# Will this change to a Trainium2 kernel pass its check?

The kernel runs 3 model parts in a row (lintf, moonenc, read2) on the 8 cores of one Trainium2 chip. It is written with Tile and Bass and kept as a source tree under src/, which a build step joins into one file. The check builds it, runs it in the instruction-level simulator with the race detector on, and compares the outputs with a reference. The source before the change passes.

## The change

~~~diff
--- a/src/lintf/mlp.py
+++ b/src/lintf/mlp.py
@@ -1,6 +1,7 @@
 from concourse import mybir
-from src.common import exchange, pipe, ready, stream, warm
+from src.common import exchange, pipe, ready, stream
 from src.lintf import config as C
+from src.read2 import table
 ACTF = mybir.ActivationFunctionType
 def up(e):
     pe, w = e.pe, e.sb("w_mup")
@@ -27,7 +28,7 @@
         eng = e.act if n else e.dve
         eng.wait_ge(e.sem("m_dn"), d + 1)
         (eng.copy(out, src) if n else eng.tensor_copy(out, src)).then_inc(e.sem(f"m_y{n}"), 1)
-def run(e, early, late, n):
+def run(e, early, late, n, units):
     s, sb = e.sem, e.sb
     done = {
         (s("m_up"), 4): [sb("h2T_a0")[:]],
@@ -47,8 +48,8 @@
             n = stream.feed(e, done, late, n)
             up(e)
             down(e)
-            warm.claim(e, done, 4)
-            warm.fill(e, 4, 8, last=True)
+            table.claim(e, done, *units, banks=[4, 5, 6, 7])
+            table.flips(e, *units, banks=[4, 5, 6, 7])
         for k in (0, 1):
             exchange.scatter(cc, sb(f"yr{k}")[:], sb(f"yT{k}")[:], "R p S c t -> S p R c t", slot=k)
     return n
--- a/src/moonenc/layer.py
+++ b/src/moonenc/layer.py
@@ -44,7 +44,7 @@
             warm.fill(e, 2, 8, last=True)
         exchange.scatter(cc, sb("m_mix_r")[:], sb("m_mixT")[:], "R p (S t) -> S p R t", block=True)
     return n
-def block(e, layer, x_name, loads, n, mid, units):
+def block(e, layer, x_name, loads, late, n, mid, units):
     s, sb, x, last = e.sem, e.sb, e.sb(x_name), layer == C.LAYERS - 1
     out = sb("m_y") if last else sb("m_x")
     got = sb("r_x") if last else sb("m_qkvT")
@@ -68,6 +68,8 @@
         with e.tc.tile_critical(name="moon_block", done=done):
             e.sp.wait_ge(s("b_o"), 1)
             n = stream.feed(e, done, loads, n)
+            e.sp.wait_ge(s("b_up"), 3)
+            n = stream.feed(e, done, late, n)
             mlp.project(e, x[:, 0:416])
             table.claim(e, done, *mid, banks=[6, 7], act_only=True)
             table.flips_on_act(e, mid[0], 0, mid[1], banks=[6, 7])
--- a/src/schedule.py
+++ b/src/schedule.py
@@ -18,15 +18,15 @@
         n = stream.section(e, lintf.residual(ins), n, "load_residual")
         n = front.run(e, [*lintf.middle(ins), *table[:2]], n)
         consts.table(e)
-        n = project.run(e, [*lintf.late(ins), *moonenc.small(ins)], n, (0, 5))
-        n = mlp.run(e, [*moonenc.up(ins, 0), *moonenc.bias(ins), *table[2:5]], [*moonenc.qkv(ins, 0), *table[5:6]], n)
+        n = project.run(e, [*lintf.late(ins), *moonenc.small(ins), *table[2:4]], n, (0, 5))
+        n = mlp.run(e, [*moonenc.up(ins, 0), *moonenc.bias(ins), *table[4:7]], [*moonenc.qkv(ins, 0), *table[7:8]], n, (5, 5))
         consts.pad(e)
-        handover.run(e, (5, 7))
+        handover.run(e, (10, 3))
         consts.moon(e)
-        n = layer.attention(e, [*moonenc.out(ins, 0), *moonenc.down(ins, 0), *table[6:10], *moonenc.qkv(ins, 1)], n, (12, 2))
-        n = layer.block(e, 0, "y0", [*moonenc.out(ins, 1), *read2.gains(ins), *table[10:12]], n, (14, 3), (17, 8))
-        n = layer.attention(e, [*moonenc.up(ins, 1), *moonenc.down(ins, 1)], n, (25, 0))
-        n = layer.block(e, 1, "m_x", [*read2.gate(ins), *read2.down(ins)], n, (25, 3), (28, 2))
+        n = layer.attention(e, [*moonenc.out(ins, 0), *moonenc.down(ins, 0), *moonenc.qkv(ins, 1)], n, (13, 2))
+        n = layer.block(e, 0, "y0", [*moonenc.out(ins, 1), *read2.gains(ins), *table[8:10]], moonenc.up(ins, 1), n, (15, 3), (18, 2))
+        n = layer.attention(e, [*moonenc.down(ins, 1), *table[10:12]], n, (20, 3))
+        n = layer.block(e, 1, "m_x", [*read2.gate(ins), *read2.down(ins)], [], n, (23, 3), (26, 4))
         read2_run.before(e)
         read2_run.after(e, rows, outs)
         nc.sync.dma_start(outs[2][:, :], e.sb("r_out")[:])
~~~

## Review

The diff moves moonenc.up(ins, 1) into a second feed in block of src/moonenc/layer.py, behind a wait for b_up at 3. This look at lines 1 to 80 of that file asks who increments b_up, in what order the engines run within block, and how attention and block hand over to each other.

~~~text
$ cat -n src/moonenc/layer.py | sed -n '1,80p'
1	from concourse import mybir
2	from src.common import evac, exchange, ready, stream, warm
3	from src.moonenc import attend, config as C, mlp, norm, qkv
4	from src.read2 import table
5	ACTF = mybir.ActivationFunctionType
6	def attention(e, loads, n, units):
7	    s, sb, tiles = e.sem, e.sb, C.TILES
8	    done = {
9	        (s("a_v"), 2): [], (s("a_s"), 2 * tiles): [],
10	        (s("a_max"), 3 * tiles): [e.pairs[0][:], sb("m_max")[:]],
11	        (s("a_sT"), tiles): [sb("m_qkvT")[:], sb("m_negm")[:]],
12	        (s("a_p"), tiles): [e.pairs[1][:], e.pairs[2][:]],
13	        (s("a_mix"), tiles): [sb("m_vaug")[:], *(sb(f"m_pT{k}")[:] for k in range(3))],
14	        (s("a_mixn"), 4): [sb("m_inv")[:]],
15	        (s("a_mix_tp"), 2): [sb("m_mixn")[:]],
16	        (s("a_mixT0"), 1): [sb("m_mixT")[:], e.pairs[3][:]], (s("a_mixT1"), 1): [sb("m_mixT")[:], e.pairs[3][:]],
17	        (s("a_spare"), 1): [sb("spare")[:], sb("power")[:]],
18	    }
19	    ready.touch(e, e.pe, "ident", banks=range(8))
20	    with exchange.meet(e, [sb("m_mix_r")]) as cc:
21	        with e.tc.tile_critical(name="moon_attend", done=done):
22	            e.sp.wait_ge(s("a_s"), 1)
23	            n = stream.feed(e, done, loads, n)
24	            warm.claim(e, done, 2)
25	            attend.rowmax(e, 0)
26	            attend.values(e)
27	            for j in range(tiles):
28	                if j + 1 < tiles:
29	                    attend.rowmax(e, j + 1)
30	                attend.weights(e, j)
31	                if j == 5:
32	                    attend.divide(e, 0)
33	                if j > 0:
34	                    attend.mix(e, j - 1)
35	            attend.turn(e, 0)
36	            attend.mix(e, 5)
37	            attend.divide(e, 1)
38	            warm.fill(e, 2, 3)
39	            attend.turn(e, 1)
40	            evac.table(e, ACTF.Gelu_apprx_tanh).then_inc(s("a_spare"), 1)
41	            if units[1]:
42	                table.claim(e, done, *units, banks=[0, 1])
43	                table.flips(e, *units, banks=[0, 1])
44	            warm.fill(e, 2, 8, last=True)
45	        exchange.scatter(cc, sb("m_mix_r")[:], sb("m_mixT")[:], "R p (S t) -> S p R t", block=True)
46	    return n
47	def block(e, layer, x_name, loads, n, mid, units):
48	    s, sb, x, last = e.sem, e.sb, e.sb(x_name), layer == C.LAYERS - 1
49	    out = sb("m_y") if last else sb("m_x")
50	    got = sb("r_x") if last else sb("m_qkvT")
51	    chain = 8 if last else 15
52	    done = {
53	        (s("b_o"), 1): [sb("m_mix_r")[:], sb("mw_o")[:]],
54	        (s("b_ln"), chain): [x[:], sb("m_st")[:], sb("m_mv")[:], sb("m_n")[:], sb("m_gm")[:], e.pairs[0][:]],
55	        (s("b_xb"), 1): [sb("m_bdown")[:]],
56	        (s("b_up"), 3): [sb("mw_up")[:], sb("m_h2T")[:]],
57	        (s("b_hid"), 3): [e.pairs[1][:], e.pairs[2][:]],
58	        (s("b_dn"), 1): [sb("m_hid")[:], sb("mw_down")[:]],
59	        (s("b_y"), 1): [sb("m_xb")[:], sb("m_x")[:], out[:], e.pairs[2][:]],
60	    }
61	    done[(s("b_spare"), 1)] = [sb("spare")[:], sb("power")[:]]
62	    if not last:
63	        done[(s("b_ln"), chain)] += [sb("m_x")[:], sb("m_ga")[:]]
64	        qkv.claim(e, done)
65	    ready.touch(e, e.pe, "mw_o", "mw_up", "mw_down", banks=range(8))
66	    ready.touch(e, e.dve, x_name, "m_gm")
67	    with exchange.meet(e, [got], sems=2) as cc:
68	        with e.tc.tile_critical(name="moon_block", done=done):
69	            e.sp.wait_ge(s("b_o"), 1)
70	            n = stream.feed(e, done, loads, n)
71	            mlp.project(e, x[:, 0:416])
72	            table.claim(e, done, *mid, banks=[6, 7], act_only=True)
73	            table.flips_on_act(e, mid[0], 0, mid[1], banks=[6, 7])
74	            norm.to_features(e, sb("m_x")[:], sb("m_h2T")[:104], sb("m_gm")[:, layer, :], 1, s("b_ln"), 1)
75	            mlp.carry(e, layer)
76	            warm.claim(e, done, 4)
77	            warm.fill(e, 4, 4)
78	            mlp.up(e)
79	            mlp.down(e, out[:])
80	            if not last:
~~~

Lines 47 to 80 of layer.py showed b_up listed at 3 for mw_up and m_h2T, and mlp.up on the engines after the feed; the incrementer was not in those lines, and attention is closed by exchange.scatter. The file went on past line 80. This look asks what block does after mlp.down when the layer is not the last.

~~~text
$ cat -n src/moonenc/layer.py | sed -n '80,100p'
80	            if not last:
81	                warm.fill(e, 4, 10)
82	            if not last:
83	                norm.to_features(e, sb("m_x")[:], sb("m_hT")[:], sb("m_ga")[:, layer + 1, :], 1, s("b_ln"), 8)
84	                qkv.project(e, s("b_ln"), 15)
85	                qkv.rotate(e)
86	                qkv.flip(e)
87	            evac.table(e, ACTF.Exp).then_inc(s("b_spare"), 1)
88	            if units[1]:
89	                table.claim(e, done, *units, banks=[0, 1])
90	                table.flips(e, *units, banks=[0, 1])
91	            warm.fill(e, 4, 14 if last else 8, last=True)
92	        if last:
93	            for k, (lo, width) in enumerate(((0, 416), (416, 160))):
94	                exchange.gather(cc, got[:, lo : lo + width], out[0:16, 0:width], "R a f -> S (R a) f", slot=k)
95	        else:
96	            qkv.send(cc, e)
97	    return n
~~~

Lines 69 and 70 of layer.py showed stream.feed behind a wait of the sp engine for b_o. The changed block calls it twice with the same done table, once behind b_up at 3. This look asks how feed in src/common/stream.py counts loads, which semaphore they raise, and what it writes into done.

~~~text
$ cat -n src/common/stream.py | sed -n '1,60p'
1	RING = 16
2	def feed(e, done, loads, first, queue=None):
3	    for k, (name, src, *view) in enumerate(loads, first):
4	        sem, dst = e.sem(f"ring{k % RING}"), e.sb(name)
5	        assert (sem, 16) not in done, f"{name}: more than {RING} loads in a section"
6	        done[(sem, 16)] = [dst[:]]
7	        (queue or e.sp).dma_start(view[0](dst) if view else dst[:], src).then_inc(sem, 16)
8	    return first + len(loads)
9	def section(e, loads, first, label, queue=None):
10	    done = {}
11	    with e.tc.tile_critical(name=label, done=done):
12	        return feed(e, done, loads, first, queue)
~~~

Lines 3 to 8 of stream.py showed that load k raises ring k mod 16 by 16, that done takes the destination tile, and that an assertion allows each ring once per section. Line 64 of layer.py calls qkv.claim before mlp.up, and lines 84 to 96 call project, rotate, flip and send after it. This look asks which tiles and semaphores those use in src/moonenc/qkv.py.

~~~text
$ cat -n src/moonenc/qkv.py | sed -n '1,70p'
1	from concourse import mybir
2	from src.common import exchange, pipe
3	from src.common.arena import BF
4	from src.moonenc import config as C
5	ALU = mybir.AluOpType
6	def project(e, chain, n):
7	    e.pe.wait_ge(chain, n)
8	    for k, bank in enumerate((4, 5, 3)):
9	        last = pipe.accumulate(e.pe, e.bank(bank, [96, 416]), [(e.sb("m_hT")[:, c, :], e.sb("mw_qkv")[:, c, k, :]) for c in range(C.KC)])
10	        if k:
11	            last.then_inc(e.sem("q_ps"), 1)
12	def rotate(e):
13	    v, s, rot, qk = e.dve, e.sem("q_rot"), e.sb("m_rot"), e.sb("m_qk")
14	    ps = e.bank(4, [96, 1024]).rearrange("p (n f) -> p n f", n=2)[:, :, 0:416].rearrange("p n (h d) -> p n h d", h=8)
15	    x = [ps[:, :, :, k : C.ROT : 2] for k in (0, 1)]
16	    cos, sin = (e.sb(n)[:].unsqueeze(1).unsqueeze(1).to_broadcast([96, 2, 8, 16]) for n in ("m_cos", "m_sin"))
17	    v.wait_ge(e.sem("q_ps"), 1)
18	    for k, (a, t) in enumerate(((x[0], cos), (x[1], sin), (x[1], cos), (x[0], sin))):
19	        last = v.tensor_tensor(rot[:, k], a, t, ALU.mult)
20	    last.then_inc(s, 1)
21	    v.wait_ge(s, 1)
22	    v.tensor_tensor(qk[:, :, :, 0 : C.ROT : 2], rot[:, 0], rot[:, 1], ALU.subtract)
23	    v.tensor_tensor(qk[:, :, :, 1 : C.ROT : 2], rot[:, 2], rot[:, 3], ALU.add).then_inc(s, 1)
24	    e.act.wait_ge(e.sem("q_ps"), 2)
25	    e.act.copy(e.sb("m_v")[:], e.bank(3, [96, 416])).then_inc(e.sem("q_cp"), 1)
26	    e.act.wait_ge(s, 1)
27	    e.act.copy(qk[:, :, :, C.ROT :], ps[:, :, :, C.ROT :]).then_inc(e.sem("q_cp"), 1)
28	def flip(e):
29	    ident, send = e.sb("ident"), e.sb("m_send")
30	    ps = [e.bank(bank, [52, 8, 96], BF) for bank in (2, 6, 7)]
31	    src = [e.sb("m_v")[:].rearrange("p (h d) -> p h d", h=8), e.sb("m_qk")[:, 0], e.sb("m_qk")[:, 1]]
32	    for k, slot in enumerate((2, 0, 1)):
33	        e.pe.wait_ge(e.sem("q_cp"), min(k + 1, 2))
34	        if k == 1:
35	            e.pe.wait_ge(e.sem("q_rot"), 2)
36	        pipe.transposes(e.pe, [(ps[k][:, h, :], src[k][:, h, :]) for h in range(8)], ident[:]).then_inc(e.sem("q_tp"), 1)
37	        eng = e.dve if k == 1 else e.act
38	        eng.wait_ge(e.sem("q_tp"), k + 1)
39	        (eng.tensor_copy if k == 1 else eng.copy)(send[:, :, slot, :], ps[k]).then_inc(e.sem(f"q_out{k % 2}"), 1)
40	def claim(e, done):
41	    s, sb = e.sem, e.sb
42	    done[(s("q_out0"), 1)] = [e.pairs[1][:]]
43	    done[(s("q_out0"), 2)] = [sb("m_send")[:], e.pairs[3][:]]
44	    done[(s("q_out1"), 1)] = [sb("m_send")[:], e.pairs[3][:]]
45	    done[(s("q_ps"), 2)] = [sb("m_hT")[:], sb("mw_qkv")[:]]
46	    done[(s("q_rot"), 2)] = [sb("m_rot")[:], sb("m_cos")[:], sb("m_sin")[:]]
47	    done[(s("q_cp"), 2)] = [e.pairs[2][:]]
48	    done[(s("q_tp"), 3)] = [sb("m_qk")[:], sb("m_v")[:], sb("ident")[:]]
49	def send(cc, e):
50	    out = e.sb("m_qkvT")[0:52].rearrange("p n (r t) -> p n r t", r=8)
51	    exchange.scatter(cc, out, e.sb("m_send")[:], "R p S n t -> S p n R t")
~~~

Lines 7 to 11 of qkv.py, with line 84 of layer.py, showed that project waits for b_ln before it reads m_hT and mw_qkv; lines 30 to 48 use banks 2, 6 and 7, pair 3 being released by q_out0 and q_out1. The diff gives other units to several sections and adds a table.claim with banks 4 to 7 in lintf/mlp.py. This look asks which tiles, counts and banks src/read2/table.py uses.

~~~text
$ cat -n src/read2/table.py | sed -n '1,70p'
1	from src.common import pipe
2	from src.common.arena import BF
3	UNITS = 30
4	def _unit(e, q, bank):
5	    g, u = divmod(q, 5)
6	    if u < 4:
7	        k, c = 2 * g + u // 2, 2 * (u % 2)
8	        ps = e.bank(bank, [128, 2, 512], BF)
9	        blocks = [(ps[:, n, 128 * b : 128 * b + 128], e.sb(f"tab{k}")[:, b, 128 * (c + n) : 128 * (c + n) + 128]) for n in (0, 1) for b in range(4)]
10	        return blocks, [(e.sb(f"tabT{k}")[:, c : c + 2, :], ps)]
11	    ps = e.bank(bank, [64, 2, 512], BF)
12	    blocks = [(ps[:, n, 128 * b : 128 * b + 128], e.sb(f"tab{2 * g + n}")[:, b, 512:576]) for n in (0, 1) for b in range(4)]
13	    return blocks, [(e.sb(f"tabT{2 * g + n}")[0:64, 4, :], ps[:, n, :]) for n in (0, 1)]
14	def claim(e, done, first, count, banks, act_only=False):
15	    s = e.sem
16	    pieces = sorted({2 * (q // 5) + n for q in range(first, first + count) for n in ((q % 5) // 2,) * (q % 5 < 4) + (0, 1) * (q % 5 == 4)})
17	    kept = [*(e.pairs[p][:] for p in sorted({k // 2 for k in banks})), *(e.sb(f"tabT{k}")[:] for k in pieces)]
18	    if act_only:
19	        done[(s("u_ps"), count)] = [e.sb("ident")[:], *(e.sb(f"tab{k}")[:] for k in pieces)]
20	        done[(s("u_ev"), count)] = kept
21	    else:
22	        done[(s("t_ps"), count)] = [e.sb("ident")[:], *(e.sb(f"tab{k}")[:] for k in pieces)]
23	        for b in (0, 1):
24	            done[(s(f"t_ev{b}"), (count + 1 - b) // 2)] = kept
25	def flips(e, first, count, banks):
26	    s, ring = e.sem, len(banks)
27	    for k in range(count):
28	        blocks, moves = _unit(e, first + k, banks[k % ring])
29	        if k >= ring:
30	            e.pe.wait_ge(s(f"t_ev{k % 2}"), (k - ring) // 2 + 1)
31	        pipe.transposes(e.pe, blocks, e.sb("ident")[:]).then_inc(s("t_ps"), 1)
32	        eng = e.act if k % 2 else e.dve
33	        eng.wait_ge(s("t_ps"), k + 1)
34	        for out, src in moves:
35	            last = eng.copy(out, src) if k % 2 else eng.tensor_copy(out, src)
36	        last.then_inc(s(f"t_ev{k % 2}"), 1)
37	def flips_on_act(e, first, start, count, banks):
38	    s, ring = e.sem, len(banks)
39	    for k in range(start, start + count):
40	        blocks, moves = _unit(e, first + k, banks[k % ring])
41	        if k >= ring:
42	            e.pe.wait_ge(s("u_ev"), k - ring + 1)
43	        pipe.transposes(e.pe, blocks, e.sb("ident")[:]).then_inc(s("u_ps"), 1)
44	        e.act.wait_ge(s("u_ps"), k + 1)
45	        for out, src in moves:
46	            last = e.act.copy(out, src)
47	        last.then_inc(s("u_ev"), 1)
~~~

Lines 6 to 16 of table.py showed that unit q covers one piece, 2*(q//5) or the next one, and both when q % 5 is 4; by lines 29 and 30, PE waits in flips for t_ev0 or t_ev1 before a bank of the ring is used again. The diff also shifts the loads of tab and mw_up. This look asks where over the whole of src/ those tiles, b_up and the ring semaphores are set and read.

~~~text
$ grep -rnE 'mw_up|\btab\{|"tab|tabT|b_up|b_hid|"ring|mw_qkv|sem_clear|"mw_down' src
src/common/arena.py:39:    **rows(116736, ("mw_up", [128, 4, 1664], BF), ("m_bdown", [96, 2, 416], BF), ("mw_o", [52, 8, 416], BF), ("mw_down", [128, 13, 416], BF)),
src/common/arena.py:40:    "qkv": rows(149504, ("mw_qkv", [104, 4, 3, 416], BF)),
src/common/arena.py:60:    **rows(0, *((f"tab{k}", [128, 4, 576], BF) for k in range(12))),
src/common/arena.py:61:    **rows(55296, *((f"tabT{k}", [128, 5, 512], BF) for k in range(12))),
src/common/stream.py:4:        sem, dst = e.sem(f"ring{k % RING}"), e.sb(name)
src/common/consts.py:25:    with e.tc.tile_critical(name="zeros", done={(s, 12): [e.sb(f"tabT{k}")[:] for k in range(12)]}):
src/common/consts.py:27:            p.memset(e.sb(f"tabT{k}")[64:128, 4, :], 0.0).then_inc(s, 1)
src/common/sems.py:3:    "pe1": "in_qk_ps o_tp m_dn b_up s_t",
src/common/sems.py:14:    "act0": "in_hT_a o_hT1 m_gelu b_hid s_p e_out0",
src/moonenc/handover.py:14:    ready.touch(e, e.pe, "ident", "mw_qkv", banks=range(8))
src/moonenc/layer.py:56:        (s("b_up"), 3): [sb("mw_up")[:], sb("m_h2T")[:]],
src/moonenc/layer.py:57:        (s("b_hid"), 3): [e.pairs[1][:], e.pairs[2][:]],
src/moonenc/layer.py:58:        (s("b_dn"), 1): [sb("m_hid")[:], sb("mw_down")[:]],
src/moonenc/layer.py:65:    ready.touch(e, e.pe, "mw_o", "mw_up", "mw_down", banks=range(8))
src/moonenc/mlp.py:15:    w, h = e.sb("mw_up"), e.sb("m_h2T")
src/moonenc/mlp.py:21:        last.then_inc(e.sem("b_up"), 1)
src/moonenc/mlp.py:22:        e.act.wait_ge(e.sem("b_up"), k + 1)
src/moonenc/mlp.py:23:        e.act.activation(e.sb("m_hid")[:, lo:hi, :], ps, ACTF.Gelu_apprx_tanh).then_inc(e.sem("b_hid"), 1)
src/moonenc/mlp.py:25:    ps, hid, w = e.bank(5, [96, 416]), e.sb("m_hid"), e.sb("mw_down")
src/moonenc/mlp.py:28:            e.pe.wait_ge(e.sem("b_hid"), m // 5 + 1)
src/moonenc/plan.py:5:    return [("mw_qkv", ins[f"moonenc_w_{n}"][layer].rearrange("(p c) e -> p c e", c=4), lambda t, k=k: t[:, :, k, :]) for k, n in enumerate("qkv")]
src/moonenc/plan.py:10:        ("mw_up", ins["moonenc_w_up"][layer].rearrange("(p c) n -> p c n", c=4), lambda t: t[:104]),
src/moonenc/plan.py:11:        ("mw_up", ins["moonenc_b_up"][layer : layer + 1, :], lambda t: t[104:105, 3, :]),
src/moonenc/plan.py:14:    return [("mw_down", ins["moonenc_w_down"][layer].rearrange("(p m) n -> p m n", m=13))]
src/moonenc/qkv.py:9:        last = pipe.accumulate(e.pe, e.bank(bank, [96, 416]), [(e.sb("m_hT")[:, c, :], e.sb("mw_qkv")[:, c, k, :]) for c in range(C.KC)])
src/moonenc/qkv.py:45:    done[(s("q_ps"), 2)] = [sb("m_hT")[:], sb("mw_qkv")[:]]
src/read2/readout.py:13:        ps, tabT, hT = e.bank(2 * (g % 2) + n, [128, 512]), e.sb(f"tabT{2 * g + n}"), e.sb("r_hT")
src/read2/readout.py:14:        last = pipe.accumulate(e.pe, ps, [(hT[:, c, :], tabT[:, c, :]) for c in range(5)])
src/read2/readout.py:65:            rows = e.sb(f"tab{2 * g + b // 4}")[:, b % 4, C.HALF * n : C.HALF * n + C.HALF]
src/read2/readout.py:84:        (s("s_l"), n): [sb("r_hT")[:], *(sb(f"tabT{k}")[:] for k in range(12))],
src/read2/readout.py:90:        (s("s_o"), n): [sb("r_pT0")[:], sb("r_pT1")[:], *(sb(f"tab{k}")[:] for k in range(12))],
src/read2/plan.py:5:    return [(f"tab{k}", rows[:, 4 * k : 4 * k + 4, :]) for k in range(12)]
src/read2/run.py:5:    ready.touch(e, e.pe, "ident", *(f"{t}{k}" for t in ("tabT", "tab") for k in range(12)), banks=range(8))
src/read2/table.py:9:        blocks = [(ps[:, n, 128 * b : 128 * b + 128], e.sb(f"tab{k}")[:, b, 128 * (c + n) : 128 * (c + n) + 128]) for n in (0, 1) for b in range(4)]
src/read2/table.py:10:        return blocks, [(e.sb(f"tabT{k}")[:, c : c + 2, :], ps)]
src/read2/table.py:12:    blocks = [(ps[:, n, 128 * b : 128 * b + 128], e.sb(f"tab{2 * g + n}")[:, b, 512:576]) for n in (0, 1) for b in range(4)]
src/read2/table.py:13:    return blocks, [(e.sb(f"tabT{2 * g + n}")[0:64, 4, :], ps[:, n, :]) for n in (0, 1)]
src/read2/table.py:17:    kept = [*(e.pairs[p][:] for p in sorted({k // 2 for k in banks})), *(e.sb(f"tabT{k}")[:] for k in pieces)]
src/read2/table.py:19:        done[(s("u_ps"), count)] = [e.sb("ident")[:], *(e.sb(f"tab{k}")[:] for k in pieces)]
src/read2/table.py:22:        done[(s("t_ps"), count)] = [e.sb("ident")[:], *(e.sb(f"tab{k}")[:] for k in pieces)]
(41 lines in all)
~~~

The grep showed that src/moonenc/mlp.py line 21 alone raises b_up, that arena.py places mw_up and the tab tiles, and that line 3 of src/common/sems.py puts b_up in one group with m_dn and others. This look asks with which names t_ps, t_ev0 and t_ev1 share a semaphore.

~~~text
$ cat -n src/common/sems.py | sed -n '1,60p'
1	SHARED = {
2	    "pe0": "in_tp o_ps m_up f_ps b_o d_ps s_l e_ps",
3	    "pe1": "in_qk_ps o_tp m_dn b_up s_t",
4	    "pe2": "in_v_ps a_s b_dn s_o",
5	    "pe3": "in_s_ps a_sT q_tp",
6	    "pe4": "in_mix a_mix q_ps",
7	    "pe5": "in_mix_tp a_mix_tp u_ps",
8	    "dve0": "in_ln o_hn f_y b_y d_y s_m e_dg",
9	    "dve1": "in_hT_v o_hT0 m_y0 s_acc e_out1",
10	    "dve5": "in_v a_mixT1",
11	    "dve2": "in_qk a_max q_out1",
12	    "dve3": "in_mixn a_mixn q_rot",
13	    "dve4": "in_hn s_sum",
14	    "act0": "in_hT_a o_hT1 m_gelu b_hid s_p e_out0",
15	    "act1": "in_elu m_y1 a_p s_al",
16	    "act5": "q_out0",
17	    "act2": "in_mixT a_mixT0 s_pT q_cp",
18	    "act4": "u_ev",
19	    "act3": "o_spare f_spare a_spare b_spare",
20	    "pool0": "in_vec o_xb",
21	    "pool1": "in_xb o_vec b_xb",
22	    "pool2": "in_rstd",
23	    "chain0": "o_ln f_ln b_ln g_n d_n e_c",
24	    "chain1": "g_h d_t",
25	}
26	OF = {name: shared for shared, names in SHARED.items() for name in names.split()}
~~~

The list showed t_ps, t_ev0 and t_ev1 in no shared group, and b_up in group pe1 with in_qk_ps, o_tp, m_dn and s_t, none of them used in block. The grep pointed to arena.py lines 39 to 61 for mw_up and the tab tiles. This look asks which tiles lie on those bytes and how sb hands them out.

~~~text
$ cat -n src/common/arena.py | sed -n '1,80p'
1	from concourse import mybir
2	BF, F32 = mybir.dt.bfloat16, mybir.dt.float32
3	SIZE = 212480
4	def rows(at, *specs):
5	    out = {}
6	    for name, shape, dtype in specs:
7	        n = 2 if dtype is BF else 4
8	        for d in shape[1:]:
9	            n *= d
10	        out[name] = (at, shape, dtype)
11	        at += n + 31 & ~31
12	    out["end"] = (at, None, None)
13	    return out
14	LINTF_FRONT = rows(
15	    55296,
16	    *((f"x{g}", [128, 2, 1024], BF) for g in range(3)),
17	    *((f"hn{i}", [128, 1024], BF) for i in range(6)),
18	    ("hT", [128, 8, 768], BF),
19	    ("wq", [128, 8, 128], BF), ("wk", [128, 8, 128], BF), ("wv", [128, 8, 128], BF),
20	    ("qz", [128, 2, 768], BF), ("kT", [128, 768], BF), ("vaug", [128, 6, 2, 65], BF),
21	    ("elu0", [128, 2, 256], F32), ("elu1", [128, 2, 256], F32),
22	    ("mixn", [128, 6, 128], BF), ("mixT", [128, 768], BF),
23	    ("in_st", [128, 6, 2, 6], F32), ("in_mv", [128, 6, 2], F32), ("den", [128, 4], F32),
24	)
25	LINTF_SCORES = rows(LINTF_FRONT["hn0"][0], *((f"sT{g}{h}", [128, 1408], BF) for g in range(2) for h in range(2)))
26	LINTF_MID = rows(
27	    116736,
28	    ("w_o", [128, 8, 1024], BF),
29	    ("w_mup", [128, 8, 512], BF), ("w_mdown", [128, 4, 1024], BF),
30	    ("h2T_a0", [128, 8, 8, 48], BF), ("h2T_a1", [128, 8, 8, 48], BF), ("hidT", [128, 4, 768], BF),
31	    ("yT0", [128, 8, 4, 96], BF), ("yT1", [128, 8, 4, 96], BF),
32	    ("yr0", [128, 8, 4, 96], BF), ("yr1", [128, 8, 4, 96], BF),
33	    ("mix_r", [128, 8, 96], BF),
34	    ("x_own", [96, 1024], BF), ("row", [96, 1024], BF), ("xb", [96, 1024], F32), ("res", [96, 1024], F32),
35	    ("h2n", [96, 1024], BF), ("h2T", [128, 2, 8, 48], BF),
36	)
37	LINTF_OUT = rows(LINTF_MID["h2n"][0], ("y0", [96, 1024], BF))
38	MOON_W = {
39	    **rows(116736, ("mw_up", [128, 4, 1664], BF), ("m_bdown", [96, 2, 416], BF), ("mw_o", [52, 8, 416], BF), ("mw_down", [128, 13, 416], BF)),
40	    "qkv": rows(149504, ("mw_qkv", [104, 4, 3, 416], BF)),
41	}
42	assert MOON_W["end"][0] <= 149504
43	MOON_W.update(MOON_W.pop("qkv"))
44	MOON = rows(
45	    161792,
46	    ("m_n", [96, 416], BF), ("m_hT", [104, 4, 96], BF), ("m_qkvT", [128, 3, 768], BF), ("m_qk", [96, 2, 8, 52], BF), ("m_v", [96, 416], BF),
47	    ("m_rot", [96, 4, 2, 8, 16], F32),
48	)
49	MOON_SEND = rows(MOON["end"][0], ("m_send", [52, 8, 3, 96], BF))
50	MOON_SMALL = rows(MOON_SEND["end"][0], ("m_vaug", [128, 6, 53], BF), ("m_negm", [128, 6], BF), ("m_inv", [128, 6], F32), ("m_max", [128, 6, 2], F32))
51	MOON_LATE = rows(
52	    180224,
53	    *((f"m_pT{k}", [128, 768], BF) for k in range(3)),
54	    ("m_mixn", [128, 6, 52], BF), ("m_mixT", [52, 768], BF), ("m_mix_r", [52, 8, 96], BF),
55	    ("m_hid", [128, 13, 96], BF), ("m_h2T", [128, 4, 96], BF),
56	)
57	MOON_X = rows(192512, ("m_x", [96, 416], F32), ("m_xb", [96, 416], F32))
58	MOON_OUT = rows(161792 + 832 + 768, ("m_y", [96, 416], BF))
59	TABLE = {
60	    **rows(0, *((f"tab{k}", [128, 4, 576], BF) for k in range(12))),
61	    **rows(55296, *((f"tabT{k}", [128, 5, 512], BF) for k in range(12))),
62	}
63	READ_W = {
64	    **rows(149504, ("r_wd1", [96, 8, 576], BF)),
65	    **rows(196096, ("r_wd0", [96, 8, 576], BF)),
66	    **rows(133120, ("r_gu", [96, 6, 2, 192], BF)),
67	    **rows(208384, ("r_go", [128, 576], BF), ("r_gm", [96, 6], BF)),
68	}
69	READ = {
70	    **rows(
71	        170880,
72	        ("r_x", [128, 576], BF), ("r_hT6", [96, 6, 128], BF), ("r_a", [128, 192], F32),
73	        ("r_hid", [128, 192], BF), ("r_hidT", [96, 2, 128], BF), ("r_rs", [128, 3], F32), ("r_rs2", [128, 2], F32), ("r_gm32", [96, 6], F32),
74	    ),
75	    **rows(
76	        116736,
77	        *((f"r_p{k}", [128, 1024], BF) for k in range(2)), *((f"r_pT{k}", [128, 8, 128], BF) for k in range(2)),
78	        ("r_acc", [128, 576], F32), ("r_h2", [128, 576], BF), ("r_hT", [128, 5, 128], BF),
79	    ),
80	    **rows(149504, ("r_o", [128, 8, 576], BF), ("r_send", [128, 576], BF)),
~~~

Lines 39, 51 to 55 and 60 to 61 of arena.py put mw_up on bytes 116736 to 130048 (4*1664*2=13312), below m_hid, and the tab and tabT tiles on 0 to 116736; how sb hands tiles out was not in those lines. This look at src/lintf/mlp.py asks whether banks 4 to 7 are free when flips replaces warm.fill.

~~~text
$ cat -n src/lintf/mlp.py | sed -n '1,60p'
1	from concourse import mybir
2	from src.common import exchange, pipe, ready, stream, warm
3	from src.lintf import config as C
4	ACTF = mybir.ActivationFunctionType
5	def up(e):
6	    pe, w = e.pe, e.sb("w_mup")
7	    for u in range(8):
8	        n, m = divmod(u, 4)
9	        ps, hT = e.bank(4 + u % 4, [128, 8, 48]), e.sb(f"h2T_a{n}")
10	        if u > 3:
11	            pe.wait_ge(e.sem("m_gelu"), u - 3)
12	        pipe.accumulate(pe, ps, [(w[:, c, m::4], hT[:, :, c, :]) for c in range(C.KC)]).then_inc(e.sem("m_up"), 1)
13	        e.act.wait_ge(e.sem("m_up"), u + 1)
14	        out = e.sb("hidT")[:, m, C.HALF * n : C.HALF * n + C.HALF].rearrange("p (r t) -> p r t", r=8)
15	        e.act.activation(out, ps, ACTF.Gelu_apprx_tanh, bias=e.sb("vec2")[:, C.BUP + m : C.BUP + m + 1]).then_inc(e.sem("m_gelu"), 1)
16	def down(e):
17	    pe, hid, w = e.pe, e.sb("hidT"), e.sb("w_mdown")
18	    for d in range(16):
19	        c, n = divmod(d, 2)
20	        ps = e.bank(d % 4, [128, 384])
21	        pe.wait_ge(e.sem("m_gelu"), 4 * n + 4)
22	        if c > 1:
23	            pe.wait_ge(e.sem(f"m_y{n}"), c - 1)
24	        half = slice(C.HALF * n, C.HALF * n + C.HALF)
25	        pipe.accumulate(pe, ps, [(w[:, m, 128 * c : 128 * c + 128], hid[:, m, half]) for m in range(C.MC)]).then_inc(e.sem("m_dn"), 1)
26	        out, src = e.sb(f"yT{c // 4}")[:, :, c % 4, 48 * n : 48 * n + 48], ps.rearrange("p (s t) -> p s t", s=8)
27	        eng = e.act if n else e.dve
28	        eng.wait_ge(e.sem("m_dn"), d + 1)
29	        (eng.copy(out, src) if n else eng.tensor_copy(out, src)).then_inc(e.sem(f"m_y{n}"), 1)
30	def run(e, early, late, n):
31	    s, sb = e.sem, e.sb
32	    done = {
33	        (s("m_up"), 4): [sb("h2T_a0")[:]],
34	        (s("m_up"), 8): [sb("h2T_a1")[:], sb("w_mup")[:]],
35	        (s("m_gelu"), 8): [sb("vec2")[:], e.pairs[2][:], e.pairs[3][:]],
36	        (s("m_y0"), 4): [sb("yT0")[:]], (s("m_y1"), 4): [sb("yT0")[:]],
37	        (s("m_dn"), 16): [sb("hidT")[:], sb("w_mdown")[:]],
38	        (s("m_y0"), 8): [sb("yT1")[:], e.pairs[0][:], e.pairs[1][:]], (s("m_y1"), 8): [sb("yT1")[:], e.pairs[0][:], e.pairs[1][:]],
39	    }
40	    ready.touch(e, e.pe, "w_mup", "w_mdown", banks=(4, 5, 6, 7))
41	    ready.touch(e, e.act, "vec2")
42	    with exchange.meet(e, [sb("yr0"), sb("yr1")], sems=2) as cc:
43	        with e.tc.tile_critical(name="lintf_mlp", done=done):
44	            e.sp.wait_ge(s("m_up"), 1)
45	            n = stream.feed(e, done, early, n)
46	            e.sp.wait_ge(s("m_up"), 8)
47	            n = stream.feed(e, done, late, n)
48	            up(e)
49	            down(e)
50	            warm.claim(e, done, 4)
51	            warm.fill(e, 4, 8, last=True)
52	        for k in (0, 1):
53	            exchange.scatter(cc, sb(f"yr{k}")[:], sb(f"yT{k}")[:], "R p S c t -> S p R c t", slot=k)
54	    return n
~~~

Lines 7 to 23 of lintf/mlp.py showed that PE passes m_gelu at 8 in down (line 21, n=1) before flips would write banks 4 to 7, the banks of up. Lines 3 to 6 of stream.py cap a section at 16 loads. This look asks which loads each plan holds, which parts of mw_up moonenc mlp.up reads before b_up, and how sem and sb are defined.

~~~text
$ grep -rnE 'ins\[|lo, hi|, w\[|w\[:|def (sem|sb|touch|late|small|middle|bias|gains|gate)\b|\bsem *=|\bsb *=' src
src/schedule.py:15:        own.load(e, e.sb("x_own"), ins["lintf_x"])
src/schedule.py:17:            own.load(e, e.sb(f"m_{name}"), ins[f"moonenc_{name}"])
src/common/env.py:9:    def sb(self, name):
src/common/env.py:14:    def sem(self, name):
src/common/ready.py:1:def touch(e, eng, *names, banks=()):
src/moonenc/handover.py:7:    s, sb = e.sem, e.sb
src/moonenc/mlp.py:17:    for k, (lo, hi) in enumerate(((0, 5), (5, 10), (10, 13))):
src/moonenc/mlp.py:19:        for m in range(lo, hi):
src/moonenc/mlp.py:20:            last = pipe.accumulate(e.pe, ps[:, m - lo, :], [(w[: 104 + (c == 3), c, m::13], h[: 104 + (c == 3), c, :]) for c in range(C.KC)])
src/moonenc/mlp.py:29:        last = e.pe.matmul(ps, hid[:, m, :], w[:, m, :], start=m == 0, stop=m == C.MC - 1)
src/moonenc/plan.py:1:def small(ins):
src/moonenc/plan.py:5:    return [("mw_qkv", ins[f"moonenc_w_{n}"][layer].rearrange("(p c) e -> p c e", c=4), lambda t, k=k: t[:, :, k, :]) for k, n in enumerate("qkv")]
src/moonenc/plan.py:7:    return [("mw_o", ins["moonenc_w_o"][layer].rearrange("(r p) n -> p r n", p=52))]
src/moonenc/plan.py:10:        ("mw_up", ins["moonenc_w_up"][layer].rearrange("(p c) n -> p c n", c=4), lambda t: t[:104]),
src/moonenc/plan.py:11:        ("mw_up", ins["moonenc_b_up"][layer : layer + 1, :], lambda t: t[104:105, 3, :]),
src/moonenc/plan.py:14:    return [("mw_down", ins["moonenc_w_down"][layer].rearrange("(p m) n -> p m n", m=13))]
src/moonenc/plan.py:15:def bias(ins):
src/moonenc/plan.py:16:    return [("m_bdown", ins["moonenc_b_down"][:, :].unsqueeze(0).to_broadcast([96, 2, 416]))]
src/moonenc/attend.py:30:    for lo, hi in ((0, 4), (4, 6)):
src/moonenc/attend.py:32:        for i in range(lo, hi):
src/moonenc/attend.py:45:    v, s, (lo, hi) = e.dve, e.sem("a_mixn"), BATCH[b]
src/moonenc/attend.py:52:    lo, hi = BATCH[b]
src/moonenc/attend.py:55:    pipe.transposes(e.pe, [(flat[:, t - lo, :], rows[:, t, :]) for t in range(lo, hi)], e.sb("ident")[:]).then_inc(e.sem("a_mix_tp"), 1)
src/moonenc/qkv.py:41:    s, sb = e.sem, e.sb
src/read2/down.py:26:    s, sb = e.sem, e.sb
src/read2/merge.py:11:        (s("e_dg"), 8): [w[:], fin[:]],
src/read2/merge.py:18:        e.act.activation(w[:], ml[:, :, 0], ACTF.Exp, bias=fin[:, 2:3]).then_inc(c, 1)
src/read2/merge.py:20:        v.tensor_tensor(wl[:], w[:], ml[:, :, 1], ALU.mult).then_inc(c, 1)
src/read2/merge.py:27:            v.tensor_scalar(dg[r][:], sb("ident")[:], w[:, r : r + 1], fin[:, 3:4], ALU.mult, ALU.mult).then_inc(s("e_dg"), 1)
src/read2/gate.py:28:    pipe.accumulate(e.pe, ps.rearrange("p n h -> p (n h)"), [(e.sb("r_hT6")[:, c, :], w[:, c, :]) for c in range(C.KC6)]).then_inc(s, 1)
src/read2/gate.py:43:    s, sb = e.sem, e.sb
src/read2/plan.py:4:    rows = ins["read2_table"][:, :].rearrange("(p j) f -> p j f", p=128)
src/read2/plan.py:6:def gate(ins):
src/read2/plan.py:7:    return [("r_gu", ins[f"read2_w_{n}"][:, :].rearrange("(p c) n -> p c n", p=96), lambda t, k=k: t[:, :, k, :]) for k, n in enumerate(("gate", "up"))]
src/read2/plan.py:8:def gains(ins):
src/read2/plan.py:10:        ("r_gm", ins["read2_g_m"][:].rearrange("(p c) -> p c", p=96)),
src/read2/plan.py:11:        ("r_go", ins["read2_g_out"][:].unsqueeze(0).to_broadcast([128, 576])),
src/read2/plan.py:14:    rows = ins["read2_w_down"][:, :].rearrange("(r p) n -> p r n", p=96)
src/read2/run.py:4:    sb = e.sb
src/lintf/mlp.py:12:        pipe.accumulate(pe, ps, [(w[:, c, m::4], hT[:, :, c, :]) for c in range(C.KC)]).then_inc(e.sem("m_up"), 1)
(53 lines in all)
~~~

Lines 17 to 20 of moonenc/mlp.py cover m from 0 to 12 in three groups, so b_up at 3 follows the last read of mw_up there; plan.py gave up two loads, out and down one, while lintf.late and moonenc.small were not printed. The grep pointed to env.py lines 9 and 14. This look asks how sb and sem create or reuse tiles and semaphores.

~~~text
$ cat -n src/common/env.py | sed -n '1,40p'
1	from src.common import arena, sems
2	class Env:
3	    def __init__(self, tc, ins, outs):
4	        self.tc, self.nc, self.ins, self.outs = tc, tc.nc, ins, outs
5	        nc = tc.nc
6	        self.pe, self.act, self.dve, self.pool, self.sp = nc.tensor, nc.scalar, nc.vector, nc.gpsimd, nc.sync
7	        self.base, self.placed, self.sems = nc.sbuf_base + 31 & ~31, {}, {}
8	        self.pairs = arena.psum(nc)
9	    def sb(self, name):
10	        if name not in self.placed:
11	            offset, shape, dtype = arena.PLAN[name]
12	            self.placed[name] = self.nc.alloc_sbuf_tensor_at(name, shape, dtype, offset=self.base + offset)
13	        return self.placed[name]
14	    def sem(self, name):
15	        name = sems.OF.get(name, name)
16	        if name not in self.sems:
17	            self.sems[name] = self.tc.alloc_semaphore(name)
18	        return self.sems[name]
19	    def bank(self, k, shape, dtype=arena.F32):
20	        pair = self.pairs[k // 2][:] if dtype is arena.F32 else self.pairs[k // 2][:].bitcast(dtype)
21	        n = 1
22	        for d in shape[1:]:
23	            n *= d
24	        flat = pair.rearrange("p b f -> p (b f)")
25	        start = (k % 2) * (flat.shape[1] // 2)
26	        ap = flat[: shape[0], start : start + n]
27	        if len(shape) == 2:
28	            return ap
29	        names = "abcd"[: len(shape) - 1]
30	        return ap.rearrange(f"p ({' '.join(names)}) -> p {' '.join(names)}", **dict(zip(names, shape[1:])))
~~~

Lines 9 to 18 of env.py place tiles at fixed offsets and reuse one semaphore per group. Still open is the cap of 16 in stream.py line 5 for the project section, which takes two more tables on top of lintf.late and moonenc.small. This look asks how many loads those two plans hold.

~~~text
$ grep -rnE '^def .*\(ins|ins\[f?"(lintf|moonenc)|return \[\(|^from src.*(lintf|plan)|for n(ame)? in \(' src
src/main.py:2:from src.lintf import plan as lintf
src/main.py:3:from src.read2 import plan as read2
src/schedule.py:4:from src.lintf import front, mlp, plan as lintf, project
src/schedule.py:5:from src.moonenc import handover, layer, plan as moonenc
src/schedule.py:6:from src.read2 import plan as read2, run as read2_run
src/schedule.py:15:        own.load(e, e.sb("x_own"), ins["lintf_x"])
src/schedule.py:16:        for name in ("cos", "sin"):
src/schedule.py:17:            own.load(e, e.sb(f"m_{name}"), ins[f"moonenc_{name}"])
src/moonenc/handover.py:3:from src.lintf import fold
src/moonenc/plan.py:1:def small(ins):
src/moonenc/plan.py:3:    return [(f"m_{n.replace('_', '')}", i[n][:, :].rearrange("l (p c) -> p l c", c=4)) for n in ("g_a", "g_m")]
src/moonenc/plan.py:4:def qkv(ins, layer):
src/moonenc/plan.py:5:    return [("mw_qkv", ins[f"moonenc_w_{n}"][layer].rearrange("(p c) e -> p c e", c=4), lambda t, k=k: t[:, :, k, :]) for k, n in enumerate("qkv")]
src/moonenc/plan.py:6:def out(ins, layer):
src/moonenc/plan.py:7:    return [("mw_o", ins["moonenc_w_o"][layer].rearrange("(r p) n -> p r n", p=52))]
src/moonenc/plan.py:8:def up(ins, layer):
src/moonenc/plan.py:10:        ("mw_up", ins["moonenc_w_up"][layer].rearrange("(p c) n -> p c n", c=4), lambda t: t[:104]),
src/moonenc/plan.py:11:        ("mw_up", ins["moonenc_b_up"][layer : layer + 1, :], lambda t: t[104:105, 3, :]),
src/moonenc/plan.py:13:def down(ins, layer):
src/moonenc/plan.py:14:    return [("mw_down", ins["moonenc_w_down"][layer].rearrange("(p m) n -> p m n", m=13))]
src/moonenc/plan.py:15:def bias(ins):
src/moonenc/plan.py:16:    return [("m_bdown", ins["moonenc_b_down"][:, :].unsqueeze(0).to_broadcast([96, 2, 416]))]
src/moonenc/qkv.py:16:    cos, sin = (e.sb(n)[:].unsqueeze(1).unsqueeze(1).to_broadcast([96, 2, 8, 16]) for n in ("m_cos", "m_sin"))
src/read2/down.py:8:    for n in (0, 1):
src/read2/readout.py:12:    for n in (0, 1):
src/read2/readout.py:62:    halves = [e.bank(6 + n, [128, C.HALF]) for n in (0, 1)]
src/read2/readout.py:64:        for n in (0, 1):
src/read2/readout.py:74:    for n in (0, 1):
src/read2/plan.py:3:def table(ins):
src/read2/plan.py:5:    return [(f"tab{k}", rows[:, 4 * k : 4 * k + 4, :]) for k in range(12)]
src/read2/plan.py:6:def gate(ins):
src/read2/plan.py:7:    return [("r_gu", ins[f"read2_w_{n}"][:, :].rearrange("(p c) n -> p c n", p=96), lambda t, k=k: t[:, :, k, :]) for k, n in enumerate(("gate", "up"))]
src/read2/plan.py:8:def gains(ins):
src/read2/plan.py:13:def down(ins):
src/read2/plan.py:15:    return [("r_wd0", rows[:, 0:8, :]), ("r_wd1", rows[:, 8:16, :])]
src/read2/table.py:9:        blocks = [(ps[:, n, 128 * b : 128 * b + 128], e.sb(f"tab{k}")[:, b, 128 * (c + n) : 128 * (c + n) + 128]) for n in (0, 1) for b in range(4)]
src/read2/table.py:12:    blocks = [(ps[:, n, 128 * b : 128 * b + 128], e.sb(f"tab{2 * g + n}")[:, b, 512:576]) for n in (0, 1) for b in range(4)]
src/read2/table.py:13:    return blocks, [(e.sb(f"tabT{2 * g + n}")[0:64, 4, :], ps[:, n, :]) for n in (0, 1)]
src/read2/table.py:16:    pieces = sorted({2 * (q // 5) + n for q in range(first, first + count) for n in ((q % 5) // 2,) * (q % 5 < 4) + (0, 1) * (q % 5 == 4)})
src/lintf/norm_in.py:3:from src.lintf import config as C
(59 lines in all)
~~~

Line 3 of moonenc/plan.py gave two loads for moonenc.small; those lines did not show the length of lintf.late, so the cap of 16 loads in the project section stays open, as does how the critical section holds PE for loads without ready.touch. The question now is whether the changed kernel passes its check.

## Verdict

1. The change loads moonenc.up(ins, 1) in block 0 instead of attention 1, loads the tables at other places and puts five flips for warm.fill in lintf/mlp.py.
2. Overwrite of mw_up, the risk that weighs most: the section boundary ordered it before; now sp waits for b_up at 3. moonenc/mlp.py:17-21 raises b_up once per group, the third after m=12, so the mw_up reads there are over. arena.py:39 gives bytes 116736 to 130048, apart from mw_qkv at 149504, which qkv.py:6-11 reads later at layer.py:84.
3. Blocking: mlp.up stands on PE and ACT, not behind sp; no cycle was seen on the lines read.
4. Banks 4 to 7: PE passes m_gelu at 8 (lintf/mlp.py:21) before flips; down uses banks 0 to 3.
5. Counts: sems.py lists neither t_ps nor t_ev in a shared group; for count 5 the claims are 5, 3 and 2, matching table.py:27-36.
6. Units: 0-4, 5-9, 10-12, 13-14, 15-17, 18-19, 20-22, 23-25 and 26-29 cover the 30 units; by table.py:4-13 and the diff each piece is loaded in an earlier section.
7. Ring: block 0 holds 1 + two gains + 2 + 2 loads, below 16. The length of lintf.late was not read, so the project section stays open, likely below 16. How Tile orders loads without a touch stays open too, likely covered at section entry.

Forecast: passes.

## The check

~~~text
tile_stack_lintf_moonenc_read2.py: 40 modules, 1423 lines
Relative error of output 0 in the simulator: 3.109e-03
Relative error of output 1 in the simulator: 3.565e-03
Relative error of output 2 in the simulator: 8.569e-03
1 passed
~~~

## What the pass rests on

The verdict's check printed 1 passed, so the open points on lintf.late and on untouched loads did not make it fail. The choice that weighs most is the sp wait for b_up at 3 in block of src/moonenc/layer.py. This run asks what the check reports once that one wait is gone.

The sp wait for b_up at 3 in src/moonenc/layer.py keeps the loads of moonenc.up(ins, 1) behind the last read of mw_up for layer 0, which PE makes in src/moonenc/mlp.py lines 17 to 21. Without it the sp engine issues both DMA writes after b_o at 1 and the earlier loads alone, with nothing printed that orders them against those PE reads inside the same critical section. The kernel should fail with a data race on mw_up between a PE matmul and a DMA write.

~~~diff
--- a/src/moonenc/layer.py
+++ b/src/moonenc/layer.py
@@ -68,7 +68,6 @@
         with e.tc.tile_critical(name="moon_block", done=done):
             e.sp.wait_ge(s("b_o"), 1)
             n = stream.feed(e, done, loads, n)
-            e.sp.wait_ge(s("b_up"), 3)
             n = stream.feed(e, done, late, n)
             mlp.project(e, x[:, 0:416])
             table.claim(e, done, *mid, banks=[6, 7], act_only=True)
~~~

The build is likely to succeed, and the run is likely to stop with RaceCondition from the race detector, naming mw_up, a DMA write on the sp queue and a PE matmul read in moon_block.

~~~text
tile_stack_lintf_moonenc_read2.py: 40 modules, 1422 lines
E   concourse.bass_interp.WorkerRaceCondition: Worker process crashed during simulation: 1 (exit code 1), 2 (exit code 1), 3 (exit code 1), 4 (exit code 1), 5 (exit code 1), 6 (exit code 1), 7 (exit code 1), 8 (exit code 1)
E   Worker 1 raised bass_rust.RaceCondition: Single-core race (core 0)
E   WRITE(timed_kernel/mw_up_977) without proper synchronization with prior op READ(timed_kernel/mw_up_977) which is PE instruction #833, but this WRITE is only synchronized with PE instructions through #800. The current op is SDMA packets on HWDGE queue of SP (qSPDynamicHW) engines 0,1,2,3,4,5,6,7,8,9,10,11,12 (#61 on engine 0).
E   Prior Instruction I-1883 :  PE Matmult wait:S[ring9]>=32 out=[dt.float32@pair1_set:[[1024, 128], [1, 96]]] in=[dt.bfloat16@timed_kernel/m_h2T_1512_set:[[384, 104], [1, 96]], dt.bfloat16@timed_kernel/mw_up_977_set:[[6656, 104], [13, 128]]] start_tensor_calc=True stop_tensor_calc=False tile_size=(128, 128) tile_position=(0, 0)  layer=timed_kernel
E   Current Instruction I-1816 :  SP DMACopy wait:S[ring13]>=32 out=[dt.bfloat16@timed_kernel/mw_up_977_set:[[6656, 104], [1, 6656]]] in=[dt.bfloat16@moonenc_w_up_set+692224:[[6656, 104], [1, 6656]]] queue=qSPDynamicHW mode=Copy oob_is_err=True cce_op=AluOpType.bypass single_packet=False ant_dge_precooked=True  update:S[ring13]+=16 layer=timed_kernel
E   Prior READ AP: PhysicalAccessPattern(ap=[[6656, 104], [13, 128]], offset=0, dtype=dt.bfloat16, dynamic_ap_info=None, memref='timed_kernel/mw_up_977', memsetref='timed_kernel/mw_up_977_set', shape_register=None, bass_ap=None)
E   Current WRITE AP: PhysicalAccessPattern(ap=[[6656, 104], [1, 6656]], offset=0, dtype=dt.bfloat16, dynamic_ap_info=None, memref='timed_kernel/mw_up_977', memsetref='timed_kernel/mw_up_977_set', shape_register=None, bass_ap=None)
E   Shadow view of prior READ:1357
E   Shadow view of current WRITE:772
E   Prior Instruction Traceback:
E     File "test_sim_stack_lintf_moonenc_read2.py", line 1161, in test_tile_stack_lintf_moonenc_read2
E       _rtest()
E     File "test_sim_stack_lintf_moonenc_read2.py", line 867, in test_tile_stack_lintf_moonenc_read2
E       _ret = tile_stack_lintf_moonenc_read2_kernel(tc, ins, outs)
E     File "src/main.py:7, in tile_stack_lintf_moonenc_read2_kernel
E       schedule__run(tc, ins, outs)
E     File "src/schedule.py:27, in schedule__run
E       n = moonenc_layer__block(e, 0, "y0", [*moonenc_plan__out(ins, 1), *read2_plan__gains(ins), *table[8:10]], moonenc_plan__up(ins, 1), n, (15, 3), (18, 2))
E     File "src/moonenc/layer.py:79, in moonenc_layer__block
E       moonenc_mlp__up(e)
E     File "src/moonenc/mlp.py:20, in moonenc_mlp__up
E       last = common_pipe__accumulate(e.pe, ps[:, m - lo, :], [(w[: 104 + (c == 3), c, m::13], h[: 104 + (c == 3), c, :]) for c in range(moonenc_config__KC)])
E     File "src/common/pipe.py:4, in common_pipe__accumulate
E       last = pe.matmul(out, lhsT, rhs, start=k == 0, stop=k == len(pairs) - 1)
E   Current Instruction Traceback:
E     File "test_sim_stack_lintf_moonenc_read2.py", line 1161, in test_tile_stack_lintf_moonenc_read2
E       _rtest()
E     File "test_sim_stack_lintf_moonenc_read2.py", line 867, in test_tile_stack_lintf_moonenc_read2
E       _ret = tile_stack_lintf_moonenc_read2_kernel(tc, ins, outs)
E     File "src/main.py:7, in tile_stack_lintf_moonenc_read2_kernel
E       schedule__run(tc, ins, outs)
E     File "src/schedule.py:27, in schedule__run
E       n = moonenc_layer__block(e, 0, "y0", [*moonenc_plan__out(ins, 1), *read2_plan__gains(ins), *table[8:10]], moonenc_plan__up(ins, 1), n, (15, 3), (18, 2))
E     File "src/moonenc/layer.py:71, in moonenc_layer__block
E       n = common_stream__feed(e, done, late, n)
E     File "src/common/stream.py:7, in common_stream__feed
E       (queue or e.sp).dma_start(view[0](dst) if view else dst[:], src).then_inc(sem, 16)
E   caused by RuntimeError: in instruction I-1816: OpDebugInfo(OpDebugInfoData { op_name: None, tensorizer_id: None, filename: Some("tile_stack_lintf_moonenc_read2.py"), lineno: Some(212), bass_funcname: Some("common_stream__feed"), kernel_name: Some("test_tile_stack_lintf_moonenc_read2:timed_kernel"), 
E   (The other workers' errors are in this exception's `raised`, and on stderr.)
1 failed
~~~

## Why

In block of src/moonenc/layer.py, the sp engine waits for b_up at 3 before it feeds moonenc.up(ins, 1) into mw_up. PE raises b_up once after each of the three groups in src/moonenc/mlp.py lines 17 to 21, the third time after its last read of mw_up in mlp.up. With that wait the check passed; with it alone removed, the check reported RaceCondition: the SP DMA write to mw_up lacked synchronization with a PE matmul read from mlp.py line 20. The runs do not isolate the moved table loads, the new units or banks 4 to 7.

The layer 1 loads of mw_up held in a later section than the layer 0 reads before the change, held behind b_up at 3 in the section of those reads, and raced in that section without the wait.

Read before the verdict: src/moonenc/layer.py:1-80, src/moonenc/layer.py:80-100, src/common/stream.py:1-60, src/moonenc/qkv.py:1-70, src/read2/table.py:1-70, src/common/sems.py:1-60, src/common/arena.py:1-80, src/lintf/mlp.py:1-60, src/common/env.py:1-40.
